# Will this change to a Trainium2 kernel pass its check?

The kernel runs 3 model parts in a row (retnet, hunyuan, clip) on the 8 cores of one Trainium2 chip. It is written with Tile and Bass and kept as a source tree under src/, which a build step joins into one file. The check builds it, runs it in the instruction-level simulator with the race detector on, and compares the outputs with a reference. The source before the change passes.

## The change

~~~diff
--- a/src/common/memory.py
+++ b/src/common/memory.py
@@ -137,7 +137,7 @@
 hunyuan.bup    7
 hunyuan.up     0 1 2 3 4 5
 hunyuan.x2     6 7
-hunyuan.warm   6 7 2 6
+hunyuan.warm   6 7 6 6 6 6
 
 clip.mm        0 1 2
 clip.s         3 4
--- a/src/hunyuan/config.py
+++ b/src/hunyuan/config.py
@@ -26,9 +26,9 @@
 S00 S01 S02 warm3 R0 S10 S11 S12 E00 R1 M200 E01 M210 M201 E02 M211 M202 E10 M212 E11 V00 R2 M300 E12 V01 M310 M301
 E20 M311 V02 M302 E21 M312 V10 V11 R3 E22 V12 X0 E30 V20 E31 V21 E32 V22 V30 V31 V32 X1
 """
-ORDER_OUTPUT = "text kv0 kn0 kv1 kn1 vecs gateo base mix0 warm3 mix1 gain share open o0 o4 o8"
+ORDER_OUTPUT = "text kv0 kn0 kv1 kn1 vecs gateo base warm2 mix0 warm5 mix1 gain share open o0 o4 o8"
 ORDER_CROSS = """
-cq0 bco cq1 cn0 cs0 cq2 cn1 cs1 cq3 cn2 ct0 late cs2 cv0 cn3 ct1 cs3 cv1 ct2 modx land tx0 cv2 ct3
+cq0 bco cq1 cn0 cs0 cq2 cn1 cs1 cq3 cn2 ct0 late cs2 cv0 cn3 ct1 cs3 cv1 ct2 modx land warm2 tx0 cv2 ct3
 modf co0 cv3 tx5 co5 tx8 warm1 co8
 """
 PARTS = {0: 5, 5: 8, 8: KT}
--- a/src/hunyuan/layer.py
+++ b/src/hunyuan/layer.py
@@ -19,7 +19,7 @@
     plan_wqkv, square,
 )
 from src.hunyuan.mod import (
-    mod_finish, mod_matvec, silu_cond, spread_qkv_bias, turn_early_vectors, turn_head_vectors, turn_vectors,
+    Matvec, mod_finish, mod_matvec, silu_cond, spread_qkv_bias, turn_early_vectors, turn_head_vectors, turn_vectors,
 )
 from src.hunyuan.output import o_group, residual_base, share_own_rows, turn_mix
 from src.hunyuan.plan import (
@@ -57,6 +57,14 @@
     part = L.keep("part_" + name, [P, every.shape[2]])
     mod_matvec(L, pieces, cols, part[:])
     block.share(every[:], part[:], name)
+def modulate_first(L, n):
+    if n == 0:
+        L.first_mod = Matvec(L, L.wm01, [slice(t, D, KT) for t in range(KT)])
+    L.first_mod.part(n)
+    if n + 1 == L.first_mod.parts:
+        part = L.keep("part_mod01", [P, L.m01.shape[2]])
+        L.first_mod.total(part[:])
+        L.before.block.share(L.m01[:], part[:], "mod01")
 def finish_first(L, _):
     L.mod01 = L.keep("mod01", [P, 22])
     mod_finish(L, L.m01[:], L.mod01[:], L.b01[:])
@@ -79,7 +87,7 @@
     "w": first_weights, "small": small_loads, "wo": second_weights, "sq": first_square, "store": store_early, "begin": begin, "heads": lambda L, _: head_tiles(L), "tables": begin_norm, "cond": lambda L, _: silu_cond(L),
     "early": lambda L, _: turn_early_vectors(L), "bias": lambda L, _: spread_qkv_bias(L),
     "gains": lambda L, _: turn_head_vectors(L),
-    "mod": lambda L, _: modulate(L, L.wm01, [slice(t, D, KT) for t in range(KT)], L.before.block, L.m01, "mod01"),
+    "mod": modulate_first,
     "finish": finish_first, "mo": ln_moments, "rs": ln_rstd, "apply": ln_apply,
     "turn": turn_tiles, "qkv": qkv_matmul, "norm": qkv_norm, "own": share_own_rows, "index": read_index,
     "modo": lambda L: modulate(L, L.wm2, COLS[0:KT], L.heads_block, L.m2, "mod2"), "qk": qk_turn, "max": early_max,
--- a/src/hunyuan/mod.py
+++ b/src/hunyuan/mod.py
@@ -20,14 +20,26 @@
 def two_parts(L, out, v):
     L.nc.vector.tensor_copy(out[:, :, 0], v)
     L.nc.vector.tensor_tensor(out[:, :, 1], v, out[:, :, 0], ALU.subtract)
+class Matvec:
+    def __init__(self, L, pieces, cols):
+        self.L, self.pieces, self.cols = L, pieces, cols
+        self.ps = L.bank("mod", [P, len(pieces) * len(cols), 2])
+    @property
+    def parts(self):
+        return 2 * len(self.pieces)
+    def part(self, n):
+        (k, i), cols = divmod(n, len(self.pieces)), self.cols
+        height = (128, 48)[k]
+        products(self.L, [(self.ps[:, i * len(cols) + j, :], self.pieces[i][k][:, c], self.L.sil[0:height, k, :], n + j == 0, k == 1)
+                          for j, c in enumerate(cols)])
+    def total(self, out):
+        self.L.nc.vector.tensor_reduce(out, self.ps[:], AXX, ALU.add)
 @scoped
-def mod_matvec(L, pieces, cols, part):
-    n = len(cols)
-    ps = L.bank("mod", [P, len(pieces) * n, 2])
-    for k, height in ((0, 128), (1, 48)):
-        products(L, [(ps[:, i * n + j, :], w[k][:, c], L.sil[0:height, k, :], i + j + k == 0, k == 1)
-                     for i, w in enumerate(pieces) for j, c in enumerate(cols)])
-    L.nc.vector.tensor_reduce(part, ps[:], AXX, ALU.add)
+def mod_matvec(L, pieces, cols, out):
+    matvec = Matvec(L, pieces, cols)
+    for n in range(matvec.parts):
+        matvec.part(n)
+    matvec.total(out)
 def mod_finish(L, every, dst, bias):
     L.nc.vector.tensor_reduce(dst, every.rearrange("p r t -> p t r"), AXX, ALU.add)
     L.nc.vector.tensor_tensor(dst, dst, bias, ALU.add)
--- a/src/schedule.py
+++ b/src/schedule.py
@@ -5,8 +5,8 @@
 from src.hunyuan.plan import modulation_tiles
 from src.retnet import layer as retnet
 BETWEEN = """
-r:x3 h:w0 h:begin0 h:small0 h:sq0 r:D0 r:X5 r:x2 r:x4 r:x5 r:n2 r:U2 h:index h:cond0 r:D1 r:F0 r:t2 r:n3 h:mod0 r:U3 h:wo0 r:D2 r:F1 r:t3 r:n4
-h:mo0 r:U4 h:store0 h:heads0 h:early0 h:bias0 r:D3 h:gains0 r:F2 r:t4 r:n5 h:mo1 r:U5
+r:x3 h:w0 h:begin0 h:small0 h:sq0 r:D0 r:X5 r:x2 r:x4 r:x5 r:n2 r:U2 h:index h:cond0 r:D1 h:mod0 r:F0 r:t2 r:n3 r:U3
+h:mod1 h:wo0 r:D2 h:mod2 r:F1 r:t3 r:n4 h:mod3 h:mo0 r:U4 h:store0 h:heads0 h:early0 h:bias0 r:D3 h:gains0 r:F2 r:t4 r:n5 h:mo1 r:U5
 """
 LAST = """
 h:store1 h:tables0 h:rs0 h:rs1 r:D4 h:apply0 h:apply1 r:t5 h:finish0 r:D5 r:F3 h:turn0 r:F4 h:mo2 h:rs2
~~~

## Review

The change splits the first modulation product into parts placed between retnet steps, adds warm entries to two orders, and remaps the PSUM banks of hunyuan.warm. What does the bank table of src/common/memory.py list near line 137?

~~~text
$ cat -n src/common/memory.py | sed -n '95,174p'
95	retnet.qk      2 1 2 6 1 3
96	retnet.pre     0 5
97	retnet.st      2 7 1 7 5 7 2 4
98	retnet.mix     0 4 5 3 4 1
99	retnet.mixT    5 3 4 6 6 0
100	retnet.o       1 7 5 7 6 7
101	retnet.x1      5 3 2 3 2 7
102	retnet.u       4 5
103	retnet.hidT    1 6 6 6 6 6
104	retnet.d       0 1 2 3
105	retnet.sum     7
106	
107	hunyuan.cond   7
108	hunyuan.mod    7 7 3
109	hunyuan.bqkv   6
110	hunyuan.heads  7
111	hunyuan.vec    6
112	hunyuan.turn   0 1 2
113	hunyuan.qk     3 4
114	hunyuan.v      5 6
115	hunyuan.turnqk 7
116	hunyuan.max    0 1 2 3 4 5 0 1 2 0 1 5
117	hunyuan.half   0 1
118	hunyuan.exp    2 4
119	hunyuan.row    7
120	hunyuan.pv     6
121	hunyuan.text   0 1
122	hunyuan.kv     4 5
123	hunyuan.textk  6
124	hunyuan.xown   1 2
125	hunyuan.mix    3
126	hunyuan.o      0 1 2
127	hunyuan.cq     0 1
128	hunyuan.cqn    2
129	hunyuan.cs     3 4 7 3 0 1 4 7
130	hunyuan.cturn  5
131	hunyuan.cpv    6
132	hunyuan.mix2   2
133	hunyuan.co     0 1 7
134	hunyuan.mean   3
135	hunyuan.var    4
136	hunyuan.gate   5
137	hunyuan.bup    7
138	hunyuan.up     0 1 2 3 4 5
139	hunyuan.x2     6 7
140	hunyuan.warm   6 7 2 6
141	
142	clip.mm        0 1 2
143	clip.s         3 4
144	clip.t         6 7 5
145	"""
146	AREAS = {name: (int(lo), int(size), STAGES.index(a), STAGES.index(b))
147	         for lo, size, name, a, b in (line.split() for line in PLAN.splitlines() if line)}
148	TURNS = {kind: [int(b) for b in banks] for kind, *banks in (line.split() for line in BANKS.splitlines() if line)}
149	def check():
150	    for name, (lo, size, a, b) in AREAS.items():
151	        assert 0 <= lo and lo + size <= END and lo % 32 == 0 and a <= b, name
152	        for other, (lo2, size2, a2, b2) in AREAS.items():
153	            apart = lo + size <= lo2 or lo2 + size2 <= lo or b < a2 or b2 < a
154	            assert other == name or apart, (name, other)
155	    assert all(0 <= b < 8 for banks in TURNS.values() for b in banks)
~~~

The table gives hunyuan.mod banks 7 7 3, hunyuan.cond bank 7, mix bank 3, mix2 bank 2, o banks 0 1 2, and warm 6 7 2 6. The table did not show how turns cycle. How does layer.py drive the steps?

~~~text
$ cat -n src/hunyuan/layer.py | sed -n '1,80p'
1	from functools import partial
2	from src.common.exchange import open_block
3	from src.common.handover import Handover
4	from src.common.names import ACTF, ALU, BF, P
5	from src.common.order import run
6	from src.common.planner import Cost
7	from src.common.tiles import spread
8	from src.hunyuan.attention import early_max, exp_scores, last_max, max_row, maxima, send_mix, weigh_values
9	from src.hunyuan.config import D, HT, KT, NT, ORDER_CROSS, ORDER_HEADS, ORDER_OUTPUT, ORDER_QKV, OWN, SL
10	from src.hunyuan.cross import (
11	    centre, co_part, cq_group, cq_norm, cross_scores, cross_turn, cross_values, deviation, squares, turn_mix2,
12	)
13	from src.hunyuan.ffn import (
14	    DOWN_COLS, down_empty, down_finish, down_matmul, down_sum, own_gate, prepare_up, residual_rows, split_gate, split_shift,
15	    up_first, up_second,
16	)
17	from src.hunyuan.loads import (
18	    EARLY, bias_rows, head_rows, plan_cond, plan_down, plan_late_vectors, plan_o, plan_square, plan_text, plan_up, plan_wmod,
19	    plan_wqkv, square,
20	)
21	from src.hunyuan.mod import (
22	    mod_finish, mod_matvec, silu_cond, spread_qkv_bias, turn_early_vectors, turn_head_vectors, turn_vectors,
23	)
24	from src.hunyuan.output import o_group, residual_base, share_own_rows, turn_mix
25	from src.hunyuan.plan import (
26	    attention_tiles, constants, cross_tiles, exchanged_tiles, ffn_tiles, head_tiles, norm_tiles, own_tiles, qkv_tiles,
27	    residual_tiles,
28	)
29	from src.hunyuan.qkv import ln_apply, ln_moments, ln_rstd, qk_turn, qkv_matmul, qkv_norm, turn_tiles
30	from src.hunyuan.text import text_gain, text_kv, text_norm, text_share, text_tiles, text_turn
31	COLS = [slice(128 * j, 128 * j + 128) for j in range(33)]
32	def begin(L, _):
33	    constants(L)
34	    norm_tiles(L)
35	def small_loads(L, _):
36	    L.stream.load(plan_cond(L) + bias_rows(L) + head_rows(L))
37	def qkv_weights(L):
38	    L.stream.load(plan_wqkv(L))
39	def first_square(L, _):
40	    L.wo = square(L, {"w_o_first": EARLY, "w_o_mid": 1, "w_o_late": 3})
41	    L.stream.load(plan_o(L, slice(0, EARLY), cut=4), depth=3)
42	def store_early(L, tt):
43	    L.stream.hold([L.before.landed[tt + 1]])
44	    L.before.store(tt)
45	def second_weights(L, _):
46	    L.wm2, plan_m2 = plan_wmod(L, "w_mod2", 22 * 128, 11 * 128)
47	    L.stream.load(plan_m2)
48	def begin_norm(L, _):
49	    qkv_tiles(L)
50	    L.nc.scalar.preload_act_table_set("natural_log_exp_and_others")
51	def first_weights(L, _):
52	    L.wm01, plan_m01 = plan_wmod(L, "w_mod01", 0, 22 * 128, pieces=2)
53	    L.stream.load(plan_m01)
54	def read_index(L):
55	    L.m.index(L.nc.vector)
56	def modulate(L, pieces, cols, block, every, name):
57	    part = L.keep("part_" + name, [P, every.shape[2]])
58	    mod_matvec(L, pieces, cols, part[:])
59	    block.share(every[:], part[:], name)
60	def finish_first(L, _):
61	    L.mod01 = L.keep("mod01", [P, 22])
62	    mod_finish(L, L.m01[:], L.mod01[:], L.b01[:])
63	def finish_mod(L, every, a, b):
64	    mod_finish(L, every, L.modT[:, a * KT:b * KT], L.vec["b_mod"][:, a * KT:b * KT])
65	def output_bias(L):
66	    L.nc.vector.tensor_tensor(L.x1T[:], L.x1T[:], spread(L.vec["b_co"], OWN), ALU.add)
67	def loads_go_on(L):
68	    L.heads_block.all_sent("sent_keys", 1, [L.kc])
69	    L.stream.open_gate(L.gate, L.kc, L.nc.gpsimd)
70	    L.heads_block.all_sent("sent_values", 1, [L.vc])
71	def ffn_modulation(L):
72	    finish_mod(L, L.m345[:], 1, 4)
73	    split_gate(L)
74	    split_shift(L)
75	def land(L):
76	    own_tiles(L)
77	    L.cross_block = open_block(L, [*L.cAll, L.rall, L.x2tok], "first0 first1 second rstd x2tok")
78	STEPS = {
79	    "w": first_weights, "small": small_loads, "wo": second_weights, "sq": first_square, "store": store_early, "begin": begin, "heads": lambda L, _: head_tiles(L), "tables": begin_norm, "cond": lambda L, _: silu_cond(L),
80	    "early": lambda L, _: turn_early_vectors(L), "bias": lambda L, _: spread_qkv_bias(L),
~~~

The table names retnet banks by turn, but the lookup code is still unseen. Where are TURNS used and products defined under src/common?

~~~text
$ grep -rnE 'TURNS|def |class ' src/common
src/common/products.py:1:def product(m, out, terms, opens=True, closes=True, shared=False):
src/common/products.py:7:def summed(L, kind, shape, terms):
src/common/products.py:11:def products(m, sums):
src/common/products.py:14:def turn(m, pairs):
src/common/products.py:19:def turn_strided(L, ps, src, n, out=None):
src/common/products.py:23:def turn_blocks(L, ps, src, blocks):
src/common/products.py:25:def keep_warm(m, ps, const, n):
src/common/handover.py:7:def group_of(ap, g, groups):
src/common/handover.py:10:class Handover:
src/common/handover.py:11:    def __init__(self, L, area, tiles, cols, groups=0):
src/common/handover.py:15:    def open(self, names, also=()):
src/common/handover.py:18:    def send(self, b, src, name):
src/common/handover.py:21:    def add_moments(self, src, stats):
src/common/handover.py:27:    def merge_moments(self, b, mv, triples, groups):
src/common/handover.py:34:    def columns(self, b):
src/common/handover.py:36:    def all_sent(self):
src/common/handover.py:38:    def rows(self, b, n):
src/common/handover.py:40:    def store(self, b):
src/common/handover.py:43:def stores(handover):
src/common/arena.py:1:from src.common.memory import AREAS, END, TURNS, check
src/common/arena.py:4:def width(shape, dtype):
src/common/arena.py:9:class Arena:
src/common/arena.py:10:    def __init__(self, tc, stack):
src/common/arena.py:14:        self.serial, self.turns = 0, dict.fromkeys(TURNS, 0)
src/common/arena.py:15:    def area(self, name):
src/common/arena.py:17:    def place(self, name, shape, dtype, offset):
src/common/arena.py:21:    def bank(self, kind, shape, dtype):
src/common/arena.py:24:        bank, name = TURNS[kind][turn % len(TURNS[kind])], kind.replace(".", "_")
src/common/arena.py:26:class Area:
src/common/arena.py:27:    def __init__(self, arena, name, start, size):
src/common/arena.py:30:    def at(self, name, shape, dtype, offset=0):
src/common/arena.py:33:    def take(self, name, shape, dtype):
src/common/arena.py:36:    def ring(self, name, shape, dtype, n):
src/common/arena.py:40:class Ring:
src/common/arena.py:41:    def __init__(self, area, name, places, shape, dtype):
src/common/arena.py:43:    def next(self, shape=None):
src/common/arena.py:46:class Tenant:
src/common/arena.py:47:    def __init__(self, arena, layer):
src/common/arena.py:49:    def area(self, name):
src/common/arena.py:54:    def take(self, area, name, shape, dtype=F32):
(188 lines in all)
~~~

Turns are taken modulo the list in arena.py lines 21-24. mod_matvec closed its bank within one scoped step; the change holds it from mod0 to mod3 across F0, U3, D2, F1 and others. How does the arena make a bank?

~~~text
$ cat -n src/common/arena.py | sed -n '1,70p'
1	from src.common.memory import AREAS, END, TURNS, check
2	from src.common.names import BF, F32, U16
3	BANK = 2048
4	def width(shape, dtype):
5	    size = 2 if dtype in (BF, U16) else 4
6	    for n in shape[1:]:
7	        size *= n
8	    return -(-size // 32) * 32
9	class Arena:
10	    def __init__(self, tc, stack):
11	        check()
12	        self.sbuf = stack.enter_context(tc.sbuf_pool(name="arena", bufs=1))
13	        self.psum = stack.enter_context(tc.psum_pool(name="banks", bufs=1))
14	        self.serial, self.turns = 0, dict.fromkeys(TURNS, 0)
15	    def area(self, name):
16	        return Area(self, name, *AREAS[name][:2])
17	    def place(self, name, shape, dtype, offset):
18	        self.serial += 1
19	        assert offset + width(shape, dtype) <= END, name
20	        return self.sbuf.tile(shape, dtype, name=f"{name}_{self.serial}", offset=offset)
21	    def bank(self, kind, shape, dtype):
22	        self.serial += 1
23	        turn, self.turns[kind] = self.turns[kind], self.turns[kind] + 1
24	        bank, name = TURNS[kind][turn % len(TURNS[kind])], kind.replace(".", "_")
25	        return self.psum.tile(shape, dtype, name=f"{name}_{self.serial}", offset=BANK * bank)
26	class Area:
27	    def __init__(self, arena, name, start, size):
28	        self.arena, self.name, self.start, self.size = arena, name, start, size
29	        self.taken = 0
30	    def at(self, name, shape, dtype, offset=0):
31	        assert offset + width(shape, dtype) <= self.size, (self.name, name, offset, self.size)
32	        return self.arena.place(name, shape, dtype, self.start + offset)
33	    def take(self, name, shape, dtype):
34	        offset, self.taken = self.taken, self.taken + width(shape, dtype)
35	        return self.at(name, shape, dtype, offset)
36	    def ring(self, name, shape, dtype, n):
37	        offset, size = self.taken, width(shape, dtype)
38	        self.taken += n * size
39	        return Ring(self, name, [offset + k * size for k in range(n)], shape, dtype)
40	class Ring:
41	    def __init__(self, area, name, places, shape, dtype):
42	        self.area, self.name, self.places, self.shape, self.dtype, self.turn = area, name, places, shape, dtype, 0
43	    def next(self, shape=None):
44	        place, self.turn = self.places[self.turn % len(self.places)], self.turn + 1
45	        return self.area.at(self.name, shape or self.shape, self.dtype, place)
46	class Tenant:
47	    def __init__(self, arena, layer):
48	        self.arena, self.layer, self.areas = arena, layer, {}
49	    def area(self, name):
50	        full = name if name in AREAS else f"{self.layer}.{name}"
51	        if full not in self.areas:
52	            self.areas[full] = self.arena.area(full)
53	        return self.areas[full]
54	    def take(self, area, name, shape, dtype=F32):
55	        return self.area(area).take(name, shape, dtype)
56	    def at(self, area, name, shape, dtype=F32, offset=0):
57	        return self.area(area).at(name, shape, dtype, offset)
58	    def ring(self, area, name, shape, dtype, n):
59	        return self.area(area).ring(name, shape, dtype, n)
60	    def bank(self, kind, shape, dtype=F32):
61	        return self.arena.bank(f"{self.layer}.{kind}", shape, dtype)
~~~

products.py defines product, products and keep_warm. How do the start flags and the fifth value of each entry work?

~~~text
$ cat -n src/common/products.py | sed -n '1,40p'
1	def product(m, out, terms, opens=True, closes=True, shared=False):
2	    terms = list(terms)
3	    for i, (lhs, rhs) in enumerate(terms):
4	        one = m.nc.tensor.matmul(
5	            out, lhs, rhs, start=opens and i == 0, stop=closes and i == len(terms) - 1, skip_group_check=shared)
6	    return one
7	def summed(L, kind, shape, terms):
8	    ps = L.bank(kind, shape)
9	    product(L, ps[:], terms)
10	    return ps
11	def products(m, sums):
12	    for out, lhs, rhs, first, last in sums:
13	        m.nc.tensor.matmul(out, lhs, rhs, start=first, stop=last, skip_group_check=True)
14	def turn(m, pairs):
15	    for dst, src in pairs:
16	        n = src.shape[0]
17	        one = m.nc.tensor.transpose(dst, src, m.ident[0:n, 0:n])
18	    return one
19	def turn_strided(L, ps, src, n, out=None):
20	    turn(L, [(ps[:, j, :], src[:, j::n]) for j in range(n)])
21	    if out is not None:
22	        L.nc.vector.tensor_copy(out=out[:], in_=ps[:])
23	def turn_blocks(L, ps, src, blocks):
24	    turn(L, [(ps[:, i, :], src[:, 128 * m:128 * m + 128]) for i, m in enumerate(blocks)])
25	def keep_warm(m, ps, const, n):
26	    for _ in range(n):
27	        m.nc.tensor.matmul(ps[:], const[:, 0:128], const[:, 0:ps.shape[1]], start=True, stop=True)
~~~

The mod bank is shared with retnet kinds that own bank 7: not qk, but st, o, x1, sum and others. Which retnet lines take banks or define steps?

~~~text
$ grep -rnE 'bank\(|summed\(|^    "[A-Za-z0-9]+":|STEPS|\.turn\(' src/retnet
src/retnet/layer.py:15:STEPS = {
src/retnet/layer.py:16:    "f": later_factors, "W": load_weights,
src/retnet/layer.py:18:    "v": v_proj, "g": g_proj,
src/retnet/layer.py:19:    "rope": rope, "V": evac_v, "G": evac_g, "s": scores, "fade": fade_scores, "pv": values,
src/retnet/layer.py:20:    "ln": norm_stats, "gate": norm_gate, "M": send_mix, "T": turn_mix, "m": share_mix, "o": out_proj, "r": residual,
src/retnet/layer.py:21:    "O": chain(out_proj, residual), "X": send_x1, "n": second_rms, "U": chain(up_proj, gelu),
src/retnet/layer.py:22:    "t": turn_hid, "D": down_proj, "F": finish,
src/retnet/layer.py:23:    "x": lambda L, b: L.stream.hold([L.x1r[b]]), "p": lambda L, b: L.stream.hold([L.recv[b]]),
src/retnet/layer.py:37:    run(L, ORDER_EMPTY, STEPS)
src/retnet/layer.py:43:    run(L, ORDER_ATTN, STEPS)
src/retnet/layer.py:45:    run(L, ORDER_LAST_MIX, STEPS)
src/retnet/layer.py:55:    run(L, ORDER_FFN, STEPS)
src/retnet/start.py:13:    v, g = ([L.bank(kind, [P, DV]) for _ in FIRST] for kind in "vg")
src/retnet/start.py:14:    qk = [L.bank("qk", [P, 4, P]) for _ in range(2)]
src/retnet/start.py:139:        ps = L.bank("pre", [P, NB, P], BF)
src/retnet/project.py:10:            L.qk_ps[b] = L.bank("qk", [P, 4, P])
src/retnet/project.py:16:    L.v_ps[b] = summed(L, "v", [P, DV], _contraction(L, b, L.wv))
src/retnet/project.py:18:    L.g_ps[b] = summed(L, "g", [P, DV], _contraction(L, b, L.wg))
src/retnet/plan.py:24:    "bn": ("small", [P, 6], F32, 2), "mv": ("small", [P, 2], F32, 2), "x1b": ("turned", [P, CW], BF, 2),
src/retnet/plan.py:25:    "x1junk": ("turned", [P, CW], BF, 1), "mixT": ("turned", [P, NE, P], BF, 4), "x1s": ("turned", [P, X1_W], U16, 3),
src/retnet/plan.py:26:    "sg": ("right", [P, DV], BF, 3), "pT": ("right", [P, NB, P], BF, 2), "mixg": ("right", [P, DV], BF, 2),
src/retnet/plan.py:27:    "hid": ("hid", [P, DV], BF, 2), "hidT": ("hidT", [P, NE, P], BF, 2), "y_stats": ("y_stats", [P, 6 * NJ], F32, 1), "part": ("ffn", [P, D], BF, 3),
src/retnet/ffn.py:9:    L.o_ps[b] = summed(L, "o", [P, CW], [(L.mr[b][:, h, j, :], L.wo[:, h, j, :]) for h in range(H) for j in range(NE)])
src/retnet/ffn.py:18:    ps = L.bank("x1", [P, NJ, P], BF)
src/retnet/ffn.py:32:    L.u_ps[b] = summed(L, "u", [P, DV], [
src/retnet/ffn.py:39:    turn_strided(L, L.bank("hidT", [P, NE, P], BF), L.hid[b], NE, L.hidT[b])
src/retnet/ffn.py:43:        ps = summed(L, "d", [P, 512], [(L.hidT[b][:, j, :], L.wdn[j][:, n:n + 512]) for j in range(NE)])
src/retnet/ffn.py:49:        total = summed(L, "sum", [P, CW], [(L.ident[:], recv[:, c, :]) for c in range(CORES)])[:]
src/retnet/retention.py:7:    L.st_ps[b] = [L.bank("st", [P, 4, P]) for _ in range(b // 4 + 1)]
src/retnet/retention.py:20:    L.mix_ps[b] = summed(L, "mix", [P, DV], [(L.pT[b][:, d, :], L.V[b - d][:]) for d in range(b + 1)])
src/retnet/retention.py:40:    turn_strided(L, L.bank("mixT", [P, NE, P], BF), L.mixg[b], NE, L.mixT[b])
~~~

arena.bank makes a new PSUM tile at 2048 times the bank. The sum kind lists bank 7 alone, and the mod tile of bank 7 now spans F0 and F1. Does retnet finish, step F, allocate that bank 7 tile between mod0 and mod3?

~~~text
$ cat -n src/retnet/ffn.py | sed -n '1,70p'
1	from src.common.names import ACTF, ALU, AXX, BF, CORES, F32, P
2	from src.common.norms import sum_squares
3	from src.common.products import summed, turn_strided
4	from src.common.tiles import spread
5	from src.retnet.config import CW, D, DV, EARLY, H, NE, NJ, SUM_ON_PE
6	from src.retnet.plan import SUM_ROOM, x1_tile
7	from src.retnet.stats import mean_square, pow_half
8	def out_proj(L, b):
9	    L.o_ps[b] = summed(L, "o", [P, CW], [(L.mr[b][:, h, j, :], L.wo[:, h, j, :]) for h in range(H) for j in range(NE)])
10	def residual(L, b):
11	    nc = L.nc
12	    L.x1b[b], L.x1[b] = L.rings["x1b"].next(), x1_tile(L, b)
13	    for out in (L.x1b[b], L.x1[b]):
14	        nc.vector.tensor_tensor(out=out[:], in0=L.o_ps[b][:], in1=L.xs[:, b, :], op=ALU.add)
15	    L.x1s[b] = L.rings["x1s"].next()
16	    sum_squares(L, L.rings["x1junk"].next()[:], L.x1[b][:], L.x1s[b][:, NJ * P:].bitcast(F32))
17	def send_x1(L, b):
18	    ps = L.bank("x1", [P, NJ, P], BF)
19	    turn_strided(L, ps, L.x1b[b], NJ)
20	    L.nc.vector.tensor_tensor(
21	        out=L.x1s[b][:, 0:NJ * P].bitcast(BF).rearrange("p (j t) -> p j t", t=P), in0=ps[:],
22	        in1=spread(L.gmT, P), op=ALU.mult,
23	    )
24	    (L.mix_block if b in EARLY else L.ffn_block).share(L.x1r[b][:], L.x1s[b][:], f"x1_{b}")
25	def second_rms(L, b):
26	    ss, mse = L.rings["ss2"].next(), L.rings["mse2"].next()
27	    L.nc.vector.reduce_sum(out=ss[:], in_=L.x1r[b][:, :, NJ * P:].bitcast(F32).rearrange("p c o -> p (c o)"), axis=AXX)
28	    mean_square(L, mse[:], ss[:])
29	    L.rs2[b] = L.rings["rs2"].next()
30	    pow_half(L, L.rs2[b][:], mse[:])
31	def up_proj(L, b):
32	    L.u_ps[b] = summed(L, "u", [P, DV], [
33	        (L.x1r[b][:, c, j * P:(j + 1) * P].bitcast(BF), L.wup[:, c, j, :]) for c in range(CORES) for j in range(NJ)])
34	def gelu(L, b):
35	    L.hid[b] = L.rings["hid"].next()
36	    L.nc.scalar.activation(L.hid[b][:], L.u_ps[b][:], ACTF.Gelu_apprx_tanh, scale=L.rs2[b][:])
37	def turn_hid(L, b):
38	    L.hidT[b] = L.rings["hidT"].next()
39	    turn_strided(L, L.bank("hidT", [P, NE, P], BF), L.hid[b], NE, L.hidT[b])
40	def down_proj(L, b):
41	    part = L.rings["part"].next()
42	    for n in range(0, D, 512):
43	        ps = summed(L, "d", [P, 512], [(L.hidT[b][:, j, :], L.wdn[j][:, n:n + 512]) for j in range(NE)])
44	        L.nc.scalar.copy(part[:, n:n + 512], ps[:])
45	    L.ffn_block.send(L.recv[b][:], part[:], f"part{b}", rearrange="R p (S n) -> S p R n", sizes={"n": CW})
46	def finish(L, b):
47	    add, recv = L.nc.vector.tensor_tensor, L.recv[b]
48	    if b in SUM_ON_PE:
49	        total = summed(L, "sum", [P, CW], [(L.ident[:], recv[:, c, :]) for c in range(CORES)])[:]
50	    else:
51	        t = L.at("xts", f"sum{b}", [P, 4, CW], F32, SUM_ROOM)
52	        add(out=t[:], in0=recv[:, 0:4, :], in1=recv[:, 4:8, :], op=ALU.add)
53	        add(out=t[:, 0:2, :], in0=t[:, 0:2, :], in1=t[:, 2:4, :], op=ALU.add)
54	        add(out=t[:, 0, :], in0=t[:, 0, :], in1=t[:, 1, :], op=ALU.add)
55	        total = t[:, 0, :]
56	    y = L.y[:, b]
57	    add(out=y[:, 0:CW].bitcast(BF), in0=total, in1=L.x1[b][:], op=ALU.add)
58	    L.handover.add_moments(y, L.rings["y_stats"].next()[:])
59	    L.handover.send(b, y, f"rows{b}")
~~~

ffn.py lines 46-49 show that F takes the bank 7 sum only for b in SUM_ON_PE. What is SUM_ON_PE, and which constants and orders stand beside it?

~~~text
$ grep -rnE 'SUM_ON_PE|ORDER_|FIRST|LAST|NB =|EARLY|D0|X[0-9]|^NB|SUM_ROOM|^WARM' src/retnet
src/retnet/stats.py:4:from src.retnet.config import D, EPS_LN, EPS_RMS, FIRST, LATER, LATER_W, NB, T
src/retnet/stats.py:24:    n = len(FIRST)
src/retnet/stats.py:29:    n = len(FIRST)
src/retnet/config.py:3:NB = T // P
src/retnet/config.py:16:FIRST = (0, 1, 2)
src/retnet/config.py:17:LATER = NB - len(FIRST)
src/retnet/config.py:19:X1_W = NJ * P + 2
src/retnet/config.py:22:EARLY = (0, 1)
src/retnet/config.py:27:WARM = 4, 1
src/retnet/config.py:28:ORDER_START = """
src/retnet/config.py:34:ORDER_EMPTY = "V0 G0 V1 G1 V2 G2"
src/retnet/config.py:35:ORDER_ATTN = """
src/retnet/config.py:40:qk5 gate4 M4 rope5 O0 v5 V5 X0 O1 s5 fade5 g5 G5 X1
src/retnet/config.py:42:ORDER_LAST_MIX = "pv5 ln5 o2 gate5 r2 T5"
src/retnet/config.py:43:ORDER_FFN = "O3 n0 X2 U0 X3 O4 t0 n1 U1 X4 O5 t1"
src/retnet/config.py:44:SUM_ON_PE = (4, 5)
src/retnet/layer.py:5:from src.retnet.config import CW, EARLY, NB, NJ, ORDER_ATTN, ORDER_EMPTY, ORDER_FFN, ORDER_LAST_MIX
src/retnet/layer.py:37:    run(L, ORDER_EMPTY, STEPS)
src/retnet/layer.py:43:    run(L, ORDER_ATTN, STEPS)
src/retnet/layer.py:45:    run(L, ORDER_LAST_MIX, STEPS)
src/retnet/layer.py:48:    later = [b for b in L.x1r if b not in EARLY]
src/retnet/layer.py:55:    run(L, ORDER_FFN, STEPS)
src/retnet/layer.py:56:    L.stream.hold([*mixed[5:], *(L.x1r[b] for b in EARLY)])
src/retnet/start.py:8:    CW, DV, FIRST, GR, GRANULES, LATER, LATER_W, NB, NJ, ORDER_START, WARM, XPARTS,
src/retnet/start.py:13:    v, g = ([L.bank(kind, [P, DV]) for _ in FIRST] for kind in "vg")
src/retnet/start.py:17:        (own["acc"], 2): [t[:] for t in (qk[0], L.wq, L.wk, *(L.xT[b] for b in FIRST))],
src/retnet/start.py:30:        last_x = max(at[b, GRANULES - 1] for b in FIRST)
src/retnet/start.py:48:            self.add(L.xs[:, len(FIRST) + i, :], L.xown[:, LATER_W - 2 * LATER:].bitcast(F32)[:, i:i + 1])
src/retnet/start.py:114:        for word in ORDER_START.split():
src/retnet/start.py:143:    return slice(((b - len(FIRST)) * NJ + j0) * P, ((b - len(FIRST)) * NJ + j1) * P)
src/retnet/start.py:145:    return L.xT[b][:, c, j, :] if b in FIRST else L.xall[:, c, piece(b, j, j + 1)].bitcast(BF)
src/retnet/plan.py:5:from src.retnet.config import CW, D, DK, DV, EARLY, FIRST, GRANULES, H, KD, LATER_W, NB, NE, NJ, T, X1_W
src/retnet/plan.py:16:X1_ROOM = 4 * XT_ROOM
src/retnet/plan.py:17:SUM_ROOM = 3 * XT_ROOM
src/retnet/plan.py:25:    "x1junk": ("turned", [P, CW], BF, 1), "mixT": ("turned", [P, NE, P], BF, 4), "x1s": ("turned", [P, X1_W], U16, 3),
src/retnet/plan.py:48:    L.sums = take("keep", "sums", [P, len(FIRST), GRANULES])
src/retnet/plan.py:51:    L.xr = land("xr", [P, len(FIRST), D], BF, ROOM_XR)
src/retnet/plan.py:57:    L.xT = {b: at("xts", f"xT{b}", [P, CORES, NJ, P], BF, b * XT_ROOM) for b in FIRST}
src/retnet/plan.py:59:    L.xall = at("xts", "xall", [P, CORES, LATER_W], U16, len(FIRST) * XT_ROOM)
src/retnet/plan.py:68:    for b in EARLY:
(50 lines in all)
~~~

SUM_ON_PE is (4, 5), so F0 to F2 take no bank. Warm entries come to six turns: 6 7 6 6 6 6. Does any cross tile of bank 6 stay live across the added warm steps?

~~~text
$ cat -n src/hunyuan/cross.py | sed -n '1,80p'
1	from src.common.names import ACTF, ALU, BF, P
2	from src.common.norms import centred, feature_sum, rsqrt_act
3	from src.common.order import scoped
4	from src.common.products import product, products, turn, turn_blocks
5	from src.common.softmax import exponents, negated_max, weighted_means
6	from src.common.tiles import rows, spread
7	from src.hunyuan.config import D, E, HALF, KT, M_TXT, OWN, PARTS
8	@scoped
9	def cq_group(L, g):
10	    acc = L.bank("cq", [P, 4, OWN])
11	    split = 8 if g == 0 else KT
12	    sums = []
13	    for k0, k1 in ((0, split), (split, KT)):
14	        for i in range(4):
15	            c0 = E * (4 * g + i)
16	            m = min(128, D - c0)
17	            for kt in range(k0, k1):
18	                sums.append((acc[0:m, i, :], L.wcq.row(kt)[:, c0:c0 + m], L.x1b[:, kt, :], i == 0 and kt == 0, kt == KT - 1))
19	    products(L, sums)
20	    hs = slice(4 * g, 4 * g + 4)
21	    L.nc.vector.tensor_tensor(L.qc[0:E, hs, :], acc[0:E, :, :], spread(L.heads["b_cq"][:, hs], OWN), ALU.add)
22	    L.squared[g] = L.q2.next()
23	    L.nc.scalar.activation(L.squared[g][:], L.qc[0:E, hs, :], ACTF.Square)
24	@scoped
25	def cq_norm(L, g):
26	    ss = L.bank("cqn", [OWN, 4])
27	    for i in range(4):
28	        product(L, ss[:, i:i + 1], [(L.squared[g][:, i, :], L.ones[0:E, 0:1])])
29	    rsqrt_act(L, L.rq[:, 4 * g:4 * g + 4], ss[:], 1.0 / E, L.eps[0:OWN])
30	@scoped
31	def cross_scores(L, g):
32	    neg, sc = L.cneg.next(), []
33	    for i in range(0, 4, 2):
34	        s = L.bank("cs", [OWN, 2, M_TXT])
35	        for k in range(2):
36	            h = 4 * g + i + k
37	            product(L, s[:, k, :], [(L.qc[0:E, h, :], L.Kall[0:E, h // 2, h % 2, :])])
38	        negated_max(L, neg[:, i:i + 2], s[:])
39	        sc.append(s)
40	    L.nc.vector.tensor_tensor(neg[:], neg[:], L.rq[:, 4 * g:4 * g + 4], ALU.mult)
41	    p = L.weights[g] = L.p.next()
42	    for i in range(4):
43	        h = 4 * g + i
44	        exponents(L, p[:, i, :], sc[i // 2][:, i % 2, :], bias=neg[:, i:i + 1], scale=L.rq[:, h:h + 1])
45	@scoped
46	def cross_turn(L, g):
47	    tp = L.bank("cturn", [P, 8, OWN], BF)
48	    turn(L, [(tp[:, 2 * i + k, :], L.weights[g][:, i, 128 * k:128 * k + 128]) for i in range(4) for k in range(2)])
49	    L.turned[g] = L.cpt.next()
50	    L.nc.vector.tensor_copy(L.turned[g][:], tp[:])
51	@scoped
52	def cross_values(L, g):
53	    pv, pt = L.bank("cpv", [OWN, 4, E + 1]), L.turned[g]
54	    for i in range(4):
55	        h = 4 * g + i
56	        product(L, pv[:, i, :], [(pt[:, 2 * i + k, :], L.Vall[:, h // 2, k, h % 2, :]) for k in range(2)])
57	    weighted_means(L, L.mix2[:, 4 * g:4 * g + 4, :], pv, L.crec.next()[:], E)
58	@scoped
59	def turn_mix2(L, m0):
60	    tp, m1 = L.bank("mix2", [P, 8, OWN], BF), PARTS[m0]
61	    turn_blocks(L, tp, rows(L.mix2[:]), range(m0, m1))
62	    L.nc.vector.tensor_copy(L.mix2T[:, m0:m1, :], tp[:, 0:m1 - m0, :])
63	@scoped
64	def co_part(L, k0):
65	    k1 = PARTS[k0]
66	    if k0 == 0:
67	        L.co_ps = [L.bank("co", [P, 4, OWN]) for _ in range(3)]
68	    for g in range(0, KT, 4):
69	        n, acc = min(4, KT - g), L.co_ps[g // 4]
70	        products(L, [(acc[:, mm, :], L.wco.row(kt)[:, 128 * (g + mm):128 * (g + mm) + 128], L.mix2T[:, kt, :],
71	                      mm == 0 and kt == 0, kt == KT - 1) for mm in range(n) for kt in range(k0, k1)])
72	        if k1 == KT:
73	            L.nc.vector.tensor_tensor(L.x2T[:, g:g + n, :], acc[:, 0:n, :], L.x1T[:, g:g + n, :], ALU.add)
74	            L.nc.scalar.copy(L.x2b[:, g:g + n, :], L.x2T[:, g:g + n, :])
75	@scoped
76	def centre(L):
77	    mean = L.bank("mean", [P, OWN])
78	    feature_sum(L, mean[:], L.ones, [L.x2b[:, m, :] for m in range(KT)])
79	    for hf in range(2):
80	        ts = slice(HALF * hf, HALF * hf + HALF)
~~~

The share of mod01 moves from before U3 to after n4, behind the D2 and F1 sends. How does a block order its names, semaphores and waits?

~~~text
$ cat -n src/common/exchange.py | sed -n '1,80p'
1	from contextlib import ExitStack
2	from src.common.names import CHIP
3	from src.common.tiles import rows, slots
4	RING, STREAMS = 36, 4
5	class Exchange:
6	    def __init__(self, m):
7	        self.m, self.scope, self.opened = m, ExitStack(), 0
8	        m.stack.push(self.scope)
9	    def open(self, landing, names, **how):
10	        self.scope.close()
11	        how = dict(stream=f"turn{self.opened % STREAMS}" if self.opened else "first") | how
12	        cc = self.scope.enter_context(self.m.tc.collective(
13	            replica_groups=CHIP, sems=len(names) if self.opened else RING, shared_outs=[t[:] for t in landing], **how))
14	        self.opened += 1
15	        return Block(self.m, cc, names)
16	def open_block(L, landing, names, **how):
17	    return L.m.exchange.open(landing, names.split() if isinstance(names, str) else names, **how)
18	class Block:
19	    def __init__(self, m, cc, names):
20	        self.m, self.cc = m, cc
21	        self.slots = dict(zip(names, list(cc.sems)[-len(names):]))
22	    def share(self, dst, src, name, **how):
23	        self.send(slots(dst), rows(src), name, repeat="R p f -> S p R f", **how)
24	    def send(self, dst, src, name, sent=None, alone=False, **how):
25	        slot, local = self.slots[name], self.slots.get(sent)
26	        inc = self.cc.remote_dma_broadcast_einops(dst, src, remote_sem=slot, local_sem=local, **how)
27	        self.cc.wait_inc(slot, inc, acquire=[dst], block_collective=alone)
28	        self.trigger = self.cc.last_trigger
29	    def all_sent(self, sent, n, sources):
30	        inc = self.m.nc.gpsimd.remote_dma_broadcast_local_sem_inc
31	        self.cc.wait_inc(
32	            self.slots[sent], n * inc, acquire_for_writing=[t[:] for t in sources], block_collective=True)
~~~

Exchange lines 20-28 give each name its own slot, and cross_values reads its bank 6 tile in the step that writes it. The new part method indexes pieces[i][k]. What does plan_wmod return, and on which bytes do its loads run?

~~~text
$ cat -n src/hunyuan/loads.py | sed -n '1,60p'
1	from src.common.names import BF, P
2	from src.common.stream import Load, Tiled
3	from src.common.tiles import row_of
4	from src.common.vectors import Stack
5	from src.hunyuan.config import D, D_TXT, E, HID, HT, KT, SL
6	def plan_cond(L):
7	    L.cond = L.keep("cond", [1, SL], BF)
8	    return [Load(L.cond[:], L.ins["cond"][:, :], tile=L.cond)]
9	def plan_wmod(L, area, c0, n, pieces=1):
10	    m = n // pieces
11	    src, out, plan, late = L.ins["w_mod"], [], [], []
12	    for i in range(pieces):
13	        wa = L.at(area, "wma", [P, m], BF, 4 * i * m)
14	        wb = L.at(area, "wmb", [48, m], BF, 4 * i * m + 2 * m)
15	        cols = slice(c0 + i * m, c0 + i * m + m)
16	        plan.append(Load(wa[:], src[0:128, cols], tile=wa))
17	        late.append(Load(wb[:], src[128:176, cols], tile=wb))
18	        out.append((wa, wb))
19	    return out, plan + late
20	def plan_wqkv(L):
21	    for i in range(3):
22	        L.wqkv[i] = L.take("w_qkv", "wqkv", [P, KT, SL], BF)
23	    return [Load(L.wqkv[i][:], L.ins[n].rearrange("(p t) n -> p t n", t=KT), tile=L.wqkv[i])
24	            for i, n in enumerate(("w_q", "w_k", "w_v"))]
25	def plan_text(L):
26	    L.memx = L.at("text", "memx", [P, 2, D_TXT], BF)
27	    L.wckv = L.at("text", "wckv", [P, 2, 8, SL], BF, 8192)
28	    weights = [Load(L.wckv[:, i, :, :], L.ins[n].rearrange("(p t) n -> p t n", t=8), tile=L.wckv)
29	               for i, n in enumerate(("w_ck", "w_cv"))]
30	    return [Load(L.memx[:], L.ins["mem"].rearrange("(t p) n -> p t n", p=P), tile=L.memx), *weights]
31	EARLY = 2
32	def square(L, areas, per=2):
33	    return Tiled(L, areas, KT, D, per)
34	def plan_o(L, chunks, cut=1):
35	    return L.wo.loads(L.ins["w_o"].rearrange("(p t) n -> p t n", p=P), chunks, cut)
36	def plan_square(L, w, name, cut=1):
37	    return w.loads(L.ins[name].rearrange("(t p) n -> p t n", p=P), cut=cut)
38	def plan_up(L):
39	    L.wup = Tiled(L, {"w_up": -(-KT // 3)}, KT, HID, 3)
40	    return L.wup.loads(L.ins["w_up"].rearrange("(t p) n -> p t n", p=P))
41	def plan_down(L):
42	    L.wdn = Tiled(L, {"w_down": HT // 2}, HT, D, 2)
43	    return L.wdn.loads(L.ins["w_down"].rearrange("(t p) n -> p t n", p=P))
44	def bias_rows(L):
45	    ins = L.ins
46	    L.bm01 = L.take("bias_rows", "bm01", [P, 2, KT], BF)
47	    L.bqkvr = L.take("bias_rows", "bqkvr", [1, 3 * SL], BF)
48	    return [Load(L.bm01[:], ins["b_mod"][0:2 * D].rearrange("(i p t) -> p i t", i=2, t=KT))] + [
49	        Load(L.bqkvr[:, i * SL:(i + 1) * SL], row_of(ins[n])) for i, n in enumerate(("b_q", "b_k", "b_v"))]
50	def head_rows(L):
51	    ins, heads = L.ins, Stack(L, "keep", "headT", 20, E)
52	    L.heads = heads
53	    return [heads.load(n, row_of(ins[n]), 1) for n in ("g_qn", "g_kn", "g_cqn", "g_ckn")] + [
54	        heads.load("b_cq", ins["b_cq"].rearrange("(h e) -> h e", e=E), 16)]
55	def plan_late_vectors(L):
56	    ins, vec, loads = L.ins, Stack(L, "keep", "vecT", 83), []
57	    L.vec = vec
58	    for name, lo in (("b_mod", 2 * D), ("b_o", 0), ("b_co", 0), ("b_down", 0), ("b_up", 0)):
59	        n = ins[name].shape[0] // 128 - lo // 128
60	        loads.append(vec.load(name, ins[name][lo:lo + 128 * n].rearrange("(m p) -> m p", p=128), n))
~~~

The mod tile now stays open across other products. Which users of bank kinds remain in hunyuan, and does one of bank 7 run between mod0 and mod3?

~~~text
$ grep -rnE 'bank\(|summed\(|turn_rows\(|\.turn\(|^ORDER' src/hunyuan
src/hunyuan/cross.py:10:    acc = L.bank("cq", [P, 4, OWN])
src/hunyuan/cross.py:26:    ss = L.bank("cqn", [OWN, 4])
src/hunyuan/cross.py:34:        s = L.bank("cs", [OWN, 2, M_TXT])
src/hunyuan/cross.py:47:    tp = L.bank("cturn", [P, 8, OWN], BF)
src/hunyuan/cross.py:53:    pv, pt = L.bank("cpv", [OWN, 4, E + 1]), L.turned[g]
src/hunyuan/cross.py:60:    tp, m1 = L.bank("mix2", [P, 8, OWN], BF), PARTS[m0]
src/hunyuan/cross.py:67:        L.co_ps = [L.bank("co", [P, 4, OWN]) for _ in range(3)]
src/hunyuan/cross.py:77:    mean = L.bank("mean", [P, OWN])
src/hunyuan/cross.py:86:    var = L.bank("var", [P, OWN])
src/hunyuan/config.py:21:ORDER_QKV = """
src/hunyuan/config.py:25:ORDER_HEADS = """
src/hunyuan/config.py:29:ORDER_OUTPUT = "text kv0 kn0 kv1 kn1 vecs gateo base mix0 warm3 mix1 gain share open o0 o4 o8"
src/hunyuan/config.py:30:ORDER_CROSS = """
src/hunyuan/output.py:14:        tp = L.bank("xown", [P, 8, OWN], BF)
src/hunyuan/output.py:19:    tp = L.bank("mix", [P, KT, HALF], BF)
src/hunyuan/output.py:26:    acc = L.bank("o", [P, 4, OWN])
src/hunyuan/text.py:15:        tp = L.bank("text", [P, 4, 256], BF)
src/hunyuan/text.py:20:    kv = summed(L, "kv", [P, 2, SL], [(L.memT[:, kt, 128 * i:128 * i + 128], L.wckv[:, :, kt, :]) for kt in range(8)])
src/hunyuan/text.py:31:    tq = L.bank("textk", [P, 2, 2, 128], BF)
src/hunyuan/plan.py:16:        keep_warm(self, self.bank("warm", [P, 512]), self.ones, n)
src/hunyuan/mod.py:8:    c = L.bank("cond", [P, 2])
src/hunyuan/mod.py:26:    ps = L.bank("mod", [P, len(pieces) * n, 2])
src/hunyuan/mod.py:42:    ps = L.bank("bqkv", [P, 2, 512])
src/hunyuan/mod.py:50:    headT = L.heads.turn("heads")
src/hunyuan/mod.py:57:    vecT = L.vec.turn("vec")
src/hunyuan/attention.py:8:    s, n, q0 = L.bank(kind, [P, 512]), keys.stop - keys.start, 128 * (3 * hf + i)
src/hunyuan/attention.py:12:    u, row, neg = L.units[n], L.bank("row", [P, 384]), L.negb.next()
src/hunyuan/attention.py:23:    st = L.bank("exp", [P, 2, 512])
src/hunyuan/attention.py:32:        u["pv"] = L.bank("pv", [P, 3, E + 1])
src/hunyuan/ffn.py:14:    bps, L.bup = L.bank("bup", [P, HT, 2]), L.keep("bup", [P, HT])
src/hunyuan/ffn.py:32:    ps = L.bank("gate", [P, 4, 128])
src/hunyuan/ffn.py:44:        tp = L.bank("x2", [P, 8, 128], BF)
src/hunyuan/ffn.py:57:    ups = [L.bank("up", [P, 8, HALF]) for _ in range(HT)]
src/hunyuan/ffn.py:66:    _up_finish(L, summed(L, "up", [P, 8, HALF], [_up_term(L, 1, ht, kt) for kt in range(KT)]), 1, ht)
src/hunyuan/ffn.py:70:    n, d = cols.stop - cols.start, host.bank("mm", [P, 512])
src/hunyuan/ffn.py:80:    return summed(host, "t", [P, SL], [(L.ident[:], L.recv[tt][:, c, :]) for c in range(8)])
src/hunyuan/qkv.py:28:        tpv = L.bank("turn", [P, 1024], BF)[:].rearrange("p (k c) -> p k c", c=256)
src/hunyuan/qkv.py:36:    qk, vv = L.bank("qk", [P, 2, SL]), L.bank("v", [P, SL])
src/hunyuan/qkv.py:55:    qn, tq = L.qn[tt], L.bank("turnqk", [P, 4, P], BF)
~~~

The grep showed the hunyuan bank 7 kinds in reach of the order: cond before mod0, heads in gains0 after mod3. None of D, F0, F1, t, n and U between them takes bank 7: sum is for blocks 4 and 5. The wma and wmb tiles are disjoint and loaded in w0. How does the check come out? How the simulator treats an open accumulation was not read and stays open.

## Verdict

1. The change spreads the mod01 products over mod0 to mod3, moves the share behind U3, D2, F1, t3 and n4, and adds two warm steps with new banks.
2. PSUM bank 7: formerly one step held it. Now it is open over D1's successors F0, t2, U3, D2, F1, t3. Their kinds have banks 1, 6, 4, 5 and 0 to 3 (memory.py 102-104); sum in bank 7 needs SUM_ON_PE = (4, 5) (ffn.py 48). cond precedes and heads (gains0) follows. The bank 7 risk is closed.
3. Start flag: n + j == 0 sets it once, as i + j + k == 0 did; k == 1 closes; total reads after part 3. Closed on order; the simulator's treatment of a group left open was not read, but co_ps stays open across cv3 and tx5 likewise.
4. Weights: both pieces load in w0 (loads.py 9-19), before mod0.
5. Share: mod01 has its own slot and no sent count (exchange.py 21-27), so moving it mixes no count; finish0 follows in LAST. Pool's wait order was not read; likely safe, since every core runs one order.
6. Warm, the weightiest risk: turns are 6, 7, 6, 6, 6, 6. The fifth falls between co0 and co8, where co_ps holds 0, 1, 7; it takes 6. The added cross warm2 lies between cv1 and cv2, whose bank 6 tiles end inside their steps. Likely a pass.

Forecast: passes.

## The check

~~~text
tile_stack_retnet_hunyuan_clip_b.py: 50 modules, 3137 lines
Relative error of output 0 in the simulator: 4.580e-03
Relative error of output 1 in the simulator: 5.369e-03
Relative error of output 2 in the simulator: 6.714e-03
1 passed
~~~

## What the pass rests on

The check passed, so bank 7 stayed usable for the split modulation, and the open simulator question did no harm. The fifth turn of hunyuan.warm, warm1 in ORDER_CROSS, falls between co0 and co8, where co_ps holds banks 0, 1 and 7. How does the build respond when that turn alone goes from bank 6 to bank 7?

The bank list of hunyuan.warm keeps the fifth turn, warm1 between tx8 and co8, off bank 7, where the third co_ps tile is written in co0 (cross.py 67-71) and still accumulates in co8. On bank 7 the first warm write has to wait for the last use of that tile, which lies in co8, whose matmuls stand behind the warm matmul in the manual order of the tensor engine. Tile should refuse this circle at the build as a deadlock, before a core runs.

~~~diff
--- a/src/common/memory.py
+++ b/src/common/memory.py
@@ -137,7 +137,7 @@
 hunyuan.bup    7
 hunyuan.up     0 1 2 3 4 5
 hunyuan.x2     6 7
-hunyuan.warm   6 7 6 6 6 6
+hunyuan.warm   6 7 6 6 7 6
 
 clip.mm        0 1 2
 clip.s         3 4
~~~

Likely a deadlock from Tile's scheduler at the build: the warm matmul should wait for the co tile of bank 7 to be released, and its release lies behind that matmul on the tensor engine.

~~~text
tile_stack_retnet_hunyuan_clip_b.py: 50 modules, 3137 lines
E   concourse.bass_interp.DeadlockException: Deadlock detected!
E   Tile hunyuan_warm_681_4155 (needed by I-4156, InstMatmult from src/common/products.py:27) is waiting for a slot of tag 'offset=14336 bytes=2048 bufs=1 align_bytes=32' of pool 'banks' (bufs=1); all of that tag's slots are held by hunyuan_co_676_4040.
E   If the tiles on a line above must be live at the same time, raise bufs= for their tag or give some of them another tag.
E   If tiles on the same bytes must be live at the same time, give one of them other bytes, for example with offset= or a larger ring window.
Core 0 deadlocked waiting for tile slot hunyuan_warm_681_4155 (space=PSUM, bytes=262144, tag=Some("offset=14336 bytes=2048 bufs=1 align_bytes=32_banks_98")) in I-4156
(cores stuck: [0]; every core's waits and its program are in check.log)
1 failed
~~~

## Why

The list of hunyuan.warm in src/common/memory.py became 6 7 6 6 6 6. In ORDER_CROSS, warm1 stands between tx8 and co8, while the three co_ps tiles, allocated in co0 and still used in co8 (src/hunyuan/cross.py), hold banks 0, 1 and 7. warm1 takes the fifth turn, bank 6, and the check passed. With that turn alone on bank 7, Tile's scheduler stopped the build with a deadlock: the warm tile waited for a slot held by a hunyuan_co tile, whose use in co8 comes after warm1 in the order. The runs do not isolate the mod tile that stays open in bank 7 from mod0 to mod3. In these versions, warm1 before co8 held on bank 2 or 6, outside the co_ps banks, and failed on bank 7, one of them.

Read before the verdict: src/common/memory.py:95-174, src/hunyuan/layer.py:1-80, src/common/arena.py:1-70, src/common/products.py:1-40, src/retnet/ffn.py:1-70, src/hunyuan/cross.py:1-80, src/common/exchange.py:1-80, src/hunyuan/loads.py:1-60.
